# Will this change to a Trainium2 kernel pass its check?

The kernel runs 3 model parts in a row (unet, mamba780, pythia1b) on the 8 cores of one Trainium2 chip. It is written with Tile and Bass and kept as a source tree under src/, which a build step joins into one file. The check builds it, runs it in the instruction-level simulator with the race detector on, and compares the outputs with a reference. The source before the change passes.

## The change

~~~diff
--- a/src/mamba/mix.py
+++ b/src/mamba/mix.py
@@ -3,7 +3,7 @@
 from src.mamba.plan import G_O
 ALU = mybir.AluOpType
 TURN, SUM = (2, 3), (6, 7, 2)
-def turn(k, s, m, soft):
+def turn(k, s, m, soft, faded, fades):
     nc, a = k.nc, k.arena
     T, V, uc, vd, dt, half = nc.tensor, nc.vector, a["ma.uc"], a["ma.vd"], a["ma.dt"], a.half(TURN[m % 2])
     s.act.hold(T, soft[m])
@@ -11,7 +11,9 @@
         s.dve.hold(T, s.values[0])
     for i in range(3):
         ins = T.transpose(out=half[:, 128 * i : 128 * i + 128], in_=uc[:, m, 128 * i : 128 * i + 128], identity=a["ident"][:, :])
-    s.pe.hold(V, s.pe.up(ins))
+    n = s.pe.up(ins)
+    fades(m)
+    s.pe.hold(V, n)
     heads = lambda ap: ap.rearrange("p i (h e) -> p i h e", e=64)
     step = dt[:, :, 2 * m : 2 * m + 2].unsqueeze(3).to_broadcast([128, 3, 2, 64])
     src = half[:, 0:POS].rearrange("p (i c) -> p i c", i=3)
--- a/src/mamba/prep.py
+++ b/src/mamba/prep.py
@@ -30,7 +30,7 @@
         for c in range(10):
             ins = T.transpose(out=a.half(RES)[:, 32 * c : 32 * c + 32], in_=y0[2][96:128, 128 * c : 128 * c + 128], identity=ident[96:128, 96:128])
         kept = s.pe.up(ins)
-        busy(k, s, 8)
+        busy(k, s, 14)
         s.pe.hold(A, turned)
         s.pe.hold(V, turned)
         for b in (0, 1, 2, 3, 4):
--- a/src/mamba/project.py
+++ b/src/mamba/project.py
@@ -1,6 +1,5 @@
 from concourse import mybir
 from src.common.tables import EXP, SILU, SOFTPLUS, preload
-from src.common.warm import busy
 from src.mamba import decay, mix, plan, prep
 from src.mamba.config import GET, IN, POS, PUT, VAL
 ALU = mybir.AluOpType
@@ -29,7 +28,7 @@
             if not scaled:
                 s.dve.hold(V, list(mixed.values())[-2])
                 scale(u)
-                s.dve.chain(V)
+            s.dve.hold(V, freed[len(mixed)])
             s.dve.up(V.tensor_scalar(out=out, in0=u, scalar1=tap(3), scalar2=None, op0=ALU.mult))
             for back in (1, 2, 3):
                 s.dve.chain(V)
@@ -38,8 +37,7 @@
             s.dve.hold(A, mixed[m])
             soft[m] = s.act.up(A.activation(out=uc[:, m, :], in_=acc[:, m, :], func=ACT.Silu))
         def gates(m):
-            scale(sg[:, m, :])
-            s.dve.hold(A)
+            s.dve.hold(A, zs[m])
             gated[m] = s.act.up(A.activation(out=sg[:, m, :], in_=sg[:, m, :], func=ACT.Silu))
         def links():
             s.act.hold(T, soft[GET])
@@ -49,63 +47,67 @@
                 ins = T.matmul(out, lhsT=uc[:, PUT, 128 * i : 128 * i + 128], rhs=uc[:, GET, 128 * i : POS], start=True, stop=True)
             s.pe.hold(A, s.pe.up(ins))
             s.act.up(A.copy(out=link[:, 0:384], in_=b0[:, 0:384]))
-            s.act.hold(V, s.act.up(A.copy(out=link[:, 384:768], in_=b1[:, 0:384])))
+            s.act.up(A.copy(out=link[:, 384:768], in_=b1[:, 0:384]))
+            return s.act.n
         def fades(m):
             for head in (2 * m, 2 * m + 1):
                 faded[head] = s.dve.up(V.tensor_tensor(out=fade[:, head, :], in0=fade[:, head, :], in1=link[:, :], op=ALU.mult))
         def spread(m):
             for head in (2 * m, 2 * m + 1):
                 decay.spread(k, s, head, ready, spent)
-        gated, faded = {}, {}
+        gated, faded, zs = {}, {}, []
         preload(k, SOFTPLUS)
         projected = decay.project(k, s)
         matmuls(wu, 128 * PUT)
-        matmuls(wu, 128 * GET)
         ready = decay.steps(k, s, projected)
         preload(k, EXP)
         keep = prep.scale(k, s)
         split = decay.turn(k, s, decay.sums(k, s, ready))
+        matmuls(wu, 128 * GET)
         keep()
         scale(x[:, 0, :])
+        ready = split()
+        convolve(PUT, True)
         scale(x[:, 1, :])
-        ready = split()
-        for m, sooner in ((0, PUT), (1, GET)):
-            matmuls(wu, 128 * m)
-            convolve(sooner, True)
-            spread(m)
+        matmuls(wu, 0)
+        spread(0)
+        convolve(GET, True)
+        matmuls(wu, 128)
+        spread(1)
         convolve(0)
         matmuls(wu, 256)
+        s.pe.done(wu)
         spread(2)
         convolve(1)
-        convolve(2)
-        s.pe.done(wu)
         preload(k, SILU)
         soften(PUT)
         soften(GET)
+        matmuls(wz, 0)
+        linked = links()
         soften(0)
-        matmuls(wz, 0)
-        gates(0)
+        soften(1)
+        convolve(2)
         matmuls(wz, 128)
-        links()
-        fades(0)
-        mix.turn(k, s, 0, soft)
-        gates(1)
-        soften(1)
-        mix.heads(k, s, 0, faded)
+        scale(sg[:, 0, :])
+        zs.append(freed[-1])
+        s.act.hold(V, linked)
+        mix.turn(k, s, 0, soft, faded, fades)
+        soften(2)
+        scale(sg[:, 1, :])
+        zs.append(freed[-1])
         matmuls(wz, 256)
         s.pe.done(wz, h)
-        fades(1)
-        mix.turn(k, s, 1, soft)
-        mix.gate(k, s, 0, gated)
-        soften(2)
+        mix.heads(k, s, 0, faded)
+        mix.turn(k, s, 1, soft, faded, fades)
         mix.heads(k, s, 1, faded)
-        gates(2)
-        fades(2)
-        mix.turn(k, s, 2, soft)
-        mix.gate(k, s, 1, gated)
+        mix.turn(k, s, 2, soft, faded, fades)
+        scale(sg[:, 2, :])
+        zs.append(freed[-1])
+        for m in range(VAL):
+            gates(m)
         mix.heads(k, s, 2, faded)
-        busy(k, s, 6, PROJ[0])
-        mix.gate(k, s, 2, gated)
+        for m in range(VAL):
+            mix.gate(k, s, m, gated)
         s.pe.owns(a["ma.wdt"], a["ones"], a["ones32"], a["upto"], a["eye"], a["sel"], a["mask"], a["ident"])
         s.act.owns(col)
         s.dve.owns(a["ma.na"], a["ma.per"], a["ma.rs"], a["ma.skip"], a["eye"], R, x, link, col)
--- a/src/schedule.py
+++ b/src/schedule.py
@@ -58,13 +58,14 @@
     unet.attention(k)
     pythia_setup.turn_keys(k, 1)
     warm(k, "warm4", 6)
+    gate(a["un.mixalla"])
+    pythia_load.cache(k, ins)
     unet.finish(k)
     mamba_setup.vectors(k, 7)
     pythia_setup.vectors(k, 7)
     warm(k, "warm5", 9)
     gate(a["y0.3"])
     pythia_load.attention(k, ins, ("w_q", "w_k", "w_v"))
-    pythia_load.cache(k, ins)
     pythia_load.up(k, ins)
     pythia_load.attention(k, ins, ("w_o",))
     mamba.enter(k)
~~~

## Review

The largest hunks of the diff lie in src/mamba/project.py. In that file, how are freed, taps, scale, convolve, matmuls, soften and gates written before the change, and which waits does each of them place?

~~~text
$ cat -n src/mamba/project.py | sed -n '1,80p'
1	from concourse import mybir
2	from src.common.tables import EXP, SILU, SOFTPLUS, preload
3	from src.common.warm import busy
4	from src.mamba import decay, mix, plan, prep
5	from src.mamba.config import GET, IN, POS, PUT, VAL
6	ALU = mybir.AluOpType
7	ACT = mybir.ActivationFunctionType
8	PROJ = (0, 1)
9	def run(k):
10	    nc, a = k.nc, k.arena
11	    T, A, V, col = nc.tensor, nc.scalar, nc.vector, a["ma.col"]
12	    h, wu, wz, R, x, acc, uc, sg, link, fade = (a["ma." + n] for n in ("h", "wu", "wz", "R", "x", "acc", "uc", "sg", "link", "fade"))
13	    with k.sections.open("ma.project") as s:
14	        banks, freed, mixed, soft, spent = [], [], {}, {}, []
15	        def matmuls(w, at):
16	            n = len(banks)
17	            bank = a.bank[PROJ[n % 2]]
18	            if n >= 2:
19	                s.dve.hold(T, freed[n - 2])
20	            for c in range(IN):
21	                ins = T.matmul(bank[:, 0:POS], lhsT=w[:, c, at : at + 128], rhs=h[:, c, :], start=c == 0, stop=c == IN - 1)
22	            banks.append((bank[:, 0:POS], s.pe.up(ins)))
23	        def scale(out):
24	            bank, n = banks[len(freed)]
25	            s.pe.hold(V, n)
26	            freed.append(s.dve.up(V.tensor_tensor(out=out, in0=bank, in1=R[:, :], op=ALU.mult)))
27	        def convolve(m, scaled=False):
28	            u, out, tap = x[:, len(mixed) % 2, :], acc[:, m, :], lambda j: col[:, plan.tap(m, j) : plan.tap(m, j) + 1]
29	            if not scaled:
30	                s.dve.hold(V, list(mixed.values())[-2])
31	                scale(u)
32	                s.dve.chain(V)
33	            s.dve.up(V.tensor_scalar(out=out, in0=u, scalar1=tap(3), scalar2=None, op0=ALU.mult))
34	            for back in (1, 2, 3):
35	                s.dve.chain(V)
36	                mixed[m] = s.dve.up(V.scalar_tensor_tensor(out=out[:, back:], in0=u[:, 0 : POS - back], scalar=tap(3 - back), in1=out[:, back:], op0=ALU.mult, op1=ALU.add))
37	        def soften(m):
38	            s.dve.hold(A, mixed[m])
39	            soft[m] = s.act.up(A.activation(out=uc[:, m, :], in_=acc[:, m, :], func=ACT.Silu))
40	        def gates(m):
41	            scale(sg[:, m, :])
42	            s.dve.hold(A)
43	            gated[m] = s.act.up(A.activation(out=sg[:, m, :], in_=sg[:, m, :], func=ACT.Silu))
44	        def links():
45	            s.act.hold(T, soft[GET])
46	            b0, b1 = a.bank[4], a.bank[5]
47	            s.act.hold(T, spent[-1])
48	            for i, out in enumerate((b0[:, 0:POS], b1[:, 0:256], b1[:, 256:384])):
49	                ins = T.matmul(out, lhsT=uc[:, PUT, 128 * i : 128 * i + 128], rhs=uc[:, GET, 128 * i : POS], start=True, stop=True)
50	            s.pe.hold(A, s.pe.up(ins))
51	            s.act.up(A.copy(out=link[:, 0:384], in_=b0[:, 0:384]))
52	            s.act.hold(V, s.act.up(A.copy(out=link[:, 384:768], in_=b1[:, 0:384])))
53	        def fades(m):
54	            for head in (2 * m, 2 * m + 1):
55	                faded[head] = s.dve.up(V.tensor_tensor(out=fade[:, head, :], in0=fade[:, head, :], in1=link[:, :], op=ALU.mult))
56	        def spread(m):
57	            for head in (2 * m, 2 * m + 1):
58	                decay.spread(k, s, head, ready, spent)
59	        gated, faded = {}, {}
60	        preload(k, SOFTPLUS)
61	        projected = decay.project(k, s)
62	        matmuls(wu, 128 * PUT)
63	        matmuls(wu, 128 * GET)
64	        ready = decay.steps(k, s, projected)
65	        preload(k, EXP)
66	        keep = prep.scale(k, s)
67	        split = decay.turn(k, s, decay.sums(k, s, ready))
68	        keep()
69	        scale(x[:, 0, :])
70	        scale(x[:, 1, :])
71	        ready = split()
72	        for m, sooner in ((0, PUT), (1, GET)):
73	            matmuls(wu, 128 * m)
74	            convolve(sooner, True)
75	            spread(m)
76	        convolve(0)
77	        matmuls(wu, 256)
78	        spread(2)
79	        convolve(1)
80	        convolve(2)
~~~

scale appends a vector count per bank, matmuls alternates PROJ banks 0 and 1 and waits for freed[n-2], and convolve waits for mixed before reusing x. The diff also changes mix.turn. In src/mamba/mix.py, which banks, tiles and counts do turn, heads and gate use?

~~~text
$ cat -n src/mamba/mix.py | sed -n '1,75p'
1	from concourse import mybir
2	from src.mamba.config import POS, SEG, VAL
3	from src.mamba.plan import G_O
4	ALU = mybir.AluOpType
5	TURN, SUM = (2, 3), (6, 7, 2)
6	def turn(k, s, m, soft):
7	    nc, a = k.nc, k.arena
8	    T, V, uc, vd, dt, half = nc.tensor, nc.vector, a["ma.uc"], a["ma.vd"], a["ma.dt"], a.half(TURN[m % 2])
9	    s.act.hold(T, soft[m])
10	    if m == 2:
11	        s.dve.hold(T, s.values[0])
12	    for i in range(3):
13	        ins = T.transpose(out=half[:, 128 * i : 128 * i + 128], in_=uc[:, m, 128 * i : 128 * i + 128], identity=a["ident"][:, :])
14	    s.pe.hold(V, s.pe.up(ins))
15	    heads = lambda ap: ap.rearrange("p i (h e) -> p i h e", e=64)
16	    step = dt[:, :, 2 * m : 2 * m + 2].unsqueeze(3).to_broadcast([128, 3, 2, 64])
17	    src = half[:, 0:POS].rearrange("p (i c) -> p i c", i=3)
18	    s.values.append(s.dve.up(V.tensor_tensor(out=heads(vd[:, :, 128 * m : 128 * m + 128]), in0=heads(src), in1=step, op=ALU.mult)))
19	def heads(k, s, m, faded):
20	    a, T = k.arena, k.nc.tensor
21	    vd, fade = a["ma.vd"], a["ma.fade"]
22	    s.dve.hold(T, max(s.values[m], faded[2 * m + 1]))
23	    for b in (0, 1):
24	        head = 2 * m + b
25	        for i in range(3):
26	            out = a.bank[SUM[m]][64 * b : 64 * b + 64, 128 * i : POS]
27	            ins = T.matmul(out, lhsT=vd[:, i, 64 * head : 64 * head + 64], rhs=fade[:, head, SEG[i] : SEG[i + 1]], start=i == 0, stop=i == 2)
28	    s.sums.append(s.pe.up(ins))
29	def gate(k, s, m, gated):
30	    nc, a = k.nc, k.arena
31	    V, A = nc.vector, nc.scalar
32	    uc, sg, y, y2, yg, col = (a["ma." + n] for n in ("uc", "sg", "y", "y2", "yg", "col"))
33	    s.pe.hold(V, s.sums[m])
34	    s.dve.up(V.scalar_tensor_tensor(out=y2[:, m, :], in0=uc[:, m, :], scalar=a["ma.skip"][:, m : m + 1], in1=a.bank[SUM[m]][:, 0:POS], op0=ALU.mult, op1=ALU.add))
35	    s.dve.chain(V)
36	    s.act.hold(V, gated[m])
37	    n = s.dve.up(V.tensor_tensor(out=y[:, m, :], in0=y2[:, m, :], in1=sg[:, m, :], op=ALU.mult))
38	    s.dve.hold(A, n)
39	    if m < VAL - 1:
40	        s.act.up(A.activation(out=y2[:, m, :], in_=y[:, m, :], func=mybir.ActivationFunctionType.Square))
41	    else:
42	        s.dve.chain(V)
43	        s.dve.up(V.tensor_tensor(out=y2[:, m, :], in0=y[:, m, :], in1=y[:, m, :], op=ALU.mult))
44	    s.act.up(A.activation(out=yg[:, m, :], in_=y[:, m, :], func=mybir.ActivationFunctionType.Copy, scale=col[:, G_O + m : G_O + m + 1]))
~~~

The project.py lines stop at line 80, and the diff moves the gates and adds s.act.n and freed[-1] as wait values. The hold, chain and up methods decide what those mean. In src/common/order.py, what does each emit, and which counts does it drop?

~~~text
$ cat -n src/common/order.py | sed -n '1,75p'
1	from contextlib import contextmanager
2	SETS = 6
3	LINES = ("pe", "act", "dve", "pool", "aux")
4	def views(tensors):
5	    return [t[:] for t in {t.name: t for t in tensors}.values()]
6	class Count:
7	    def __init__(self, tc, name):
8	        self.sem, self.n, self.tensors, self.early = tc.alloc_semaphore(name), 0, [], {}
9	    def up(self, ins, by=1):
10	        ins.then_inc(self.sem, by)
11	        self.n += by
12	        return self.n
13	    def hold(self, engine, n=None):
14	        n = self.n if n is None else n
15	        if n > 0:
16	            engine.wait_ge(self.sem, n)
17	    def owns(self, *tensors):
18	        self.tensors += tensors
19	    def done(self, *tensors):
20	        self.early.setdefault(self.n, []).extend(tensors)
21	    def chain(self, engine):
22	        self.hold(engine)
23	class Section:
24	    def __init__(self, counts):
25	        for c in counts:
26	            c.n, c.tensors, c.early = 0, [], {}
27	        self.pe, self.act, self.dve, self.pool, self.aux = counts
28	        self.rows, self.values, self.sums = [], [], []
29	    def all_own(self, *tensors):
30	        for c in (self.pe, self.act, self.dve, self.pool, self.aux):
31	            if c.n:
32	                c.owns(*tensors)
33	class Sections:
34	    def __init__(self, tc):
35	        self.tc, self.turn = tc, 0
36	        self.sets = [[Count(tc, f"{line}{i}") for line in LINES] for i in range(SETS)]
37	    @contextmanager
38	    def open(self, name):
39	        counts = self.sets[self.turn % SETS]
40	        self.turn += 1
41	        done, s, nc = {}, Section(counts), self.tc.nc
42	        with self.tc.tile_critical(name=name, done=done):
43	            yield s
44	            for c, engine in zip(counts, (nc.tensor, nc.scalar, nc.vector, nc.gpsimd)):
45	                if c.n in c.early and c.tensors:
46	                    c.hold(engine)
47	                    c.up(engine.nop())
48	            for c in counts:
49	                for n, tensors in sorted({**c.early, **({c.n: c.early.get(c.n, []) + c.tensors} if c.n else {})}.items()):
50	                    done[(c.sem, n)] = views(tensors)
~~~

order.py shows chain is a plain wait on the newest count and hold takes any given count; mix.py:22 shows heads waits for max of values and faded. The banks of spread, steps, sums and split are not read yet. In src/mamba/decay.py, which banks and engines do they use, and on which counts do they wait?

~~~text
$ cat -n src/mamba/decay.py | sed -n '1,80p'
1	from concourse import mybir
2	from src.mamba.config import IN, POS, SEG
3	ALU = mybir.AluOpType
4	ACT = mybir.ActivationFunctionType
5	DT, COL, ROW = 2, 3, 2
6	PAIRS = ((4, 5), (6, 7))
7	def project(k, s):
8	    a, T = k.arena, k.nc.tensor
9	    for i in range(3):
10	        for c in range(IN):
11	            ins = T.matmul(a.bank[DT][:, 6 * i : 6 * i + 6], lhsT=a["ma.h"][:, c, 128 * i : 128 * i + 128], rhs=a["ma.wdt"][:, c, :], start=c == 0, stop=c == IN - 1)
12	    return s.pe.up(ins)
13	def steps(k, s, projected):
14	    nc, a = k.nc, k.arena
15	    V, dt, dta = nc.vector, a["ma.dt"], a["ma.dta"]
16	    bank, flat = a.bank[DT], dt[:, :, :].rearrange("p i h -> p (i h)")
17	    s.pe.hold(V, projected)
18	    for i in range(3):
19	        s.dve.up(V.scalar_tensor_tensor(out=dt[:, i, :], in0=bank[:, 6 * i : 6 * i + 6], scalar=a["ma.rs"][:, i : i + 1], in1=a["ma.per"][:, 12:18], op0=ALU.mult, op1=ALU.add))
20	    s.dve.hold(nc.scalar)
21	    s.act.hold(V, s.act.up(nc.scalar.activation(out=flat, in_=flat, func=ACT.Softplus)))
22	    rate, d3 = a["ma.na"][:, :].unsqueeze(1).to_broadcast([128, 3, 6]), a["ma.d3"]
23	    s.dve.up(V.tensor_tensor(out=dta[:, :, :], in0=dt[:, :, :], in1=rate, op=ALU.mult))
24	    s.dve.chain(V)
25	    for term in range(3):
26	        ready = s.dve.up(V.tensor_copy(out=d3[:, :, 6 * term : 6 * term + 6], in_=dta[:, :, :]))
27	        s.dve.chain(V)
28	        if term < 2:
29	            s.dve.up(V.tensor_tensor(out=dta[:, :, :], in0=dta[:, :, :], in1=d3[:, :, 6 * term : 6 * term + 6], op=ALU.subtract))
30	            s.dve.chain(V)
31	    return ready
32	def sums(k, s, ready):
33	    nc, a = k.nc, k.arena
34	    T, V, d3, upto, nrun, col = nc.tensor, nc.vector, a["ma.d3"], a["upto"], a["ma.nrun"], a.bank[COL]
35	    s.dve.hold(T, ready)
36	    for i in range(3):
37	        for r in range(i + 1):
38	            for term in range(3):
39	                lhs = upto[:, :] if r == i else a["ones"][:, :]
40	                ins = T.matmul(col[:, 6 * i : 6 * i + 6], lhsT=lhs, rhs=d3[:, r, 6 * term : 6 * term + 6], start=r == 0 and term == 0, stop=r == i and term == 2)
41	    s.pe.hold(V, s.pe.up(ins))
42	    return s.dve.up(V.tensor_scalar_mul(nrun[:, :, :].rearrange("p i h -> p (i h)"), col[:, 0:18], -1.0))
43	def turn(k, s, ready):
44	    nc, a = k.nc, k.arena
45	    T, V, R3, row = nc.tensor, nc.vector, a["ma.R3"], a.bank[ROW]
46	    s.dve.hold(T, ready)
47	    for i in range(3):
48	        ins = T.transpose(out=row[0:6, 128 * i : 128 * i + 128], in_=a["ma.nrun"][:, i, :], identity=a["eye"][:, :])
49	    n = s.pe.up(ins)
50	    rest, lo, minus = a["ma.run"], a["ma.lo"], row[0:6, 0:POS]
51	    def split():
52	        s.pe.hold(V, n)
53	        s.dve.up(V.tensor_scalar_mul(R3[0:6, :], minus, -1.0))
54	        s.dve.chain(V)
55	        s.dve.up(V.scalar_tensor_tensor(out=rest[:, :], in0=minus, scalar=-1.0, in1=R3[0:6, :], op0=ALU.mult, op1=ALU.subtract))
56	        s.dve.chain(V)
57	        s.dve.up(V.tensor_copy(out=lo[:, :], in_=rest[:, :]))
58	        s.dve.chain(V)
59	        s.dve.up(V.tensor_copy(out=R3[32:38, :], in_=lo[:, :]))
60	        return s.dve.up(V.tensor_tensor(out=R3[64:70, :], in0=rest[:, :], in1=lo[:, :], op=ALU.subtract))
61	    return split
62	def spread(k, s, h, ready, spent):
63	    nc, a = k.nc, k.arena
64	    T, A, R3, sel = nc.tensor, nc.scalar, a["ma.R3"], a["sel"]
65	    s.dve.hold(T, ready)
66	    if h >= 2:
67	        s.act.hold(T, spent[h - 2])
68	    banks = [a.bank[b] for b in PAIRS[h % 2]]
69	    marks = []
70	    for i in range(3):
71	        n, out = POS - 128 * i, banks[0][:, 0:POS] if i == 0 else banks[1][:, 256 * (i - 1) : 256 * (i - 1) + POS - 128 * i]
72	        T.matmul(out, lhsT=sel[:, h, :], rhs=R3[:, 128 * i : POS], start=True, stop=False)
73	        ins = T.matmul(out[:, 0:128], lhsT=a["ident"][:, :], rhs=a["mask"][:, :], start=False, stop=True)
74	        if i != 1:
75	            marks.append(s.pe.up(ins))
76	    for i in range(3):
77	        s.pe.hold(A, marks[min(i, 1)])
78	        src = banks[0][:, 0:POS] if i == 0 else banks[1][:, 256 * (i - 1) : 256 * (i - 1) + POS - 128 * i]
79	        n = s.act.up(A.activation(out=a["ma.fade"][:, h, SEG[i] : SEG[i + 1]], in_=src, func=ACT.Exp, bias=a["ma.nrun"][:, i, h : h + 1], scale=1.0))
80	    spent.append(n)
~~~

The order.py lines showed what hold emits and what done records, but not what keep does. The diff moves the GET matmuls past prep.scale and raises a busy call to 14. In src/mamba/prep.py, which banks and tiles do scale and keep touch, and which waits surround them and busy?

~~~text
$ cat -n src/mamba/prep.py | sed -n '1,80p'
1	from concourse import mybir
2	from src.common.norm import rsqrt
3	from src.common.warm import busy
4	from src.mamba.config import CH, EPS, POS
5	from src.mamba.plan import G_A
6	ALU = mybir.AluOpType
7	ACT = mybir.ActivationFunctionType
8	RES, SCALE = 5, 6
9	CUT = 768
10	def run(k):
11	    nc, a = k.nc, k.arena
12	    T, A, V = nc.tensor, nc.scalar, nc.vector
13	    y0, h, ss, rs, junk, col, res, ident = [a[f"y0.{i}"] for i in range(3)], *(a["ma." + n] for n in ("h", "ss", "rs", "junk", "col", "res")), a["ident"]
14	    with k.sections.open("ma.prep") as s:
15	        def squares(i):
16	            s.act.chain(A)
17	            s.act.up(A.activation(out=junk[:, 0:CUT], in_=y0[i][:, 0:CUT], func=ACT.Square, accum_out=ss[:, i, 0:1]))
18	            s.act.chain(A)
19	            s.act.up(A.activation(out=junk[:, 0:256], in_=y0[i][:, 0:256], func=ACT.Square, accum_out=ss[:, i, 1:2]))
20	            x = y0[i][:, CUT:1280]
21	            s.dve.chain(V)
22	            s.dve.up(V.scalar_tensor_tensor(out=junk[:, CUT:1280], in0=x, scalar=1.0, in1=x, op0=ALU.mult, op1=ALU.mult, accum_out=ss[:, i, 2:3]))
23	        for i in range(3):
24	            for c in range(10):
25	                at = 384 * (c % 2) + 128 * i
26	                ins = T.transpose(out=a.half(c // 2)[:, at : at + 128], in_=y0[i][:, 128 * c : 128 * c + 128], identity=ident[:, :])
27	            turned = s.pe.up(ins)
28	            if i < 2:
29	                squares(i)
30	        for c in range(10):
31	            ins = T.transpose(out=a.half(RES)[:, 32 * c : 32 * c + 32], in_=y0[2][96:128, 128 * c : 128 * c + 128], identity=ident[96:128, 96:128])
32	        kept = s.pe.up(ins)
33	        busy(k, s, 8)
34	        s.pe.hold(A, turned)
35	        s.pe.hold(V, turned)
36	        for b in (0, 1, 2, 3, 4):
37	            for c in (2 * b, 2 * b + 1):
38	                src = a.half(b)[:, 384 * (c % 2) : 384 * (c % 2) + POS]
39	                for t in (c, c + 10) if c < 2 else (c,):
40	                    gain = col[:, G_A + t : G_A + t + 1]
41	                    if b in (0, 2, 3):
42	                        s.dve.up(V.tensor_scalar(out=h[:, t, :], in0=src, scalar1=gain, scalar2=None, op0=ALU.mult))
43	                    else:
44	                        s.act.up(A.activation(out=h[:, t, :], in_=src, func=ACT.Copy, scale=gain))
45	        s.act.done(h)
46	        s.dve.done(h)
47	        squares(2)
48	        s.act.hold(V)
49	        s.dve.chain(V)
50	        s.dve.up(V.tensor_reduce(out=rs[:, :], in_=ss[:, :, :], axis=mybir.AxisListType.X, op=ALU.add))
51	        s.dve.hold(nc.gpsimd)
52	        rsqrt(k, s, rs[:, :], rs[:, :], EPS, 1.0 / CH)
53	        s.pool.done(rs)
54	        s.pe.hold(V, kept)
55	        tail = a.half(RES)[:, 0:320].rearrange("p (c t) -> p c t", t=32)
56	        s.dve.up(V.tensor_copy(out=res[:, 0:10, :], in_=tail[:, :, 8:32]))
57	        s.dve.up(V.tensor_copy(out=res[:, 10:12, :], in_=tail[:, 0:2, 8:32]))
58	        s.dve.owns(res, junk, ss)
59	        for c in (s.pe, s.act, s.dve):
60	            c.owns(*y0, *a.bank[0:6])
61	        s.pe.owns(ident)
62	        s.act.owns(col, junk, ss)
63	        s.dve.owns(col)
64	def scale(k, s):
65	    nc, a = k.nc, k.arena
66	    V, T, dg, rs = nc.vector, nc.tensor, a["ma.dg"], a["ma.rs"]
67	    for i in range(3):
68	        n = s.dve.up(V.tensor_scalar(out=dg[:, i, :], in0=a["eye"][:, :], scalar1=rs[:, i : i + 1], scalar2=None, op0=ALU.mult))
69	    s.dve.hold(T, n)
70	    for i in range(3):
71	        ins = T.matmul(a.bank[SCALE][:, 128 * i : 128 * i + 128], lhsT=a["ones32"][:, :], rhs=dg[:, i, :], start=True, stop=True)
72	    n = s.pe.up(ins)
73	    def evacuate():
74	        s.pe.hold(V, n)
75	        s.dve.up(V.tensor_copy(out=a["ma.R"][:, :], in_=a.bank[SCALE][:, 0:POS]))
76	        s.dve.chain(V)
77	    return evacuate
78	def wrap(k):
79	    with k.sections.open("ma.wrap") as s:
80	        for i in range(3):
~~~

The mix.py and order.py lines did not show where the tiles lie. The diff reorders writers of x, acc, uc, sg, link, fade and y2. Where in src/ are the ma tiles placed, and where are they named?

~~~text
$ grep -rnE '"ma\.|ma\.(x|acc|uc|sg|link|fade|vd|y2|yg)|def half|def busy|def preload' src
src/mamba/mix.py:8:    T, V, uc, vd, dt, half = nc.tensor, nc.vector, a["ma.uc"], a["ma.vd"], a["ma.dt"], a.half(TURN[m % 2])
src/mamba/mix.py:21:    vd, fade = a["ma.vd"], a["ma.fade"]
src/mamba/mix.py:32:    uc, sg, y, y2, yg, col = (a["ma." + n] for n in ("uc", "sg", "y", "y2", "yg", "col"))
src/mamba/mix.py:34:    s.dve.up(V.scalar_tensor_tensor(out=y2[:, m, :], in0=uc[:, m, :], scalar=a["ma.skip"][:, m : m + 1], in1=a.bank[SUM[m]][:, 0:POS], op0=ALU.mult, op1=ALU.add))
src/mamba/tail.py:14:    T, V, y2, yg, wo, ones, pay = nc.tensor, nc.vector, a["ma.y2"], a["ma.yg"], a["ma.wo"], a["ones"], a["ma.pay"]
src/mamba/tail.py:16:    with k.sections.open("ma.partial") as s:
src/mamba/tail.py:33:    T, V, pays, tot, xp, res = nc.tensor, nc.vector, a["ma.pays"], a["ma.tot"], a["xp"], a["ma.res"]
src/mamba/tail.py:35:    with k.sections.open("ma.finish") as s:
src/mamba/tail.py:48:        mid = a["ma.mid"]
src/mamba/layer.py:14:    gather(k.tc, (a["ma.pays"][:, :, :].bitcast(words), a["ma.pay"][:, :].bitcast(words), "R p n -> S p R n", None))
src/mamba/layer.py:19:    part, total = a["ma.part"][:, :, :, :].rearrange("p s i c -> p (s i c)"), a["ma.sum"][:, :, :].rearrange("p i c -> p (i c)")
src/mamba/layer.py:24:    gather(k.tc, (a["ma.y1"][:, :, :], a["ma.y1s"][:, :, :], "R p i c -> S p i (R c)", None), stream="y1")
src/mamba/layer.py:26:    k.nc.sync.dma_start(out=outs[1][:, :].rearrange("(i p) c -> p i c", p=128), in_=k.arena["ma.y1"][:, :, :])
src/mamba/decay.py:11:            ins = T.matmul(a.bank[DT][:, 6 * i : 6 * i + 6], lhsT=a["ma.h"][:, c, 128 * i : 128 * i + 128], rhs=a["ma.wdt"][:, c, :], start=c == 0, stop=c == IN - 1)
src/mamba/decay.py:15:    V, dt, dta = nc.vector, a["ma.dt"], a["ma.dta"]
src/mamba/decay.py:19:        s.dve.up(V.scalar_tensor_tensor(out=dt[:, i, :], in0=bank[:, 6 * i : 6 * i + 6], scalar=a["ma.rs"][:, i : i + 1], in1=a["ma.per"][:, 12:18], op0=ALU.mult, op1=ALU.add))
src/mamba/decay.py:22:    rate, d3 = a["ma.na"][:, :].unsqueeze(1).to_broadcast([128, 3, 6]), a["ma.d3"]
src/mamba/decay.py:34:    T, V, d3, upto, nrun, col = nc.tensor, nc.vector, a["ma.d3"], a["upto"], a["ma.nrun"], a.bank[COL]
src/mamba/decay.py:45:    T, V, R3, row = nc.tensor, nc.vector, a["ma.R3"], a.bank[ROW]
src/mamba/decay.py:48:        ins = T.transpose(out=row[0:6, 128 * i : 128 * i + 128], in_=a["ma.nrun"][:, i, :], identity=a["eye"][:, :])
src/mamba/decay.py:50:    rest, lo, minus = a["ma.run"], a["ma.lo"], row[0:6, 0:POS]
src/mamba/decay.py:64:    T, A, R3, sel = nc.tensor, nc.scalar, a["ma.R3"], a["sel"]
src/mamba/decay.py:79:        n = s.act.up(A.activation(out=a["ma.fade"][:, h, SEG[i] : SEG[i + 1]], in_=src, func=ACT.Exp, bias=a["ma.nrun"][:, i, h : h + 1], scale=1.0))
src/mamba/project.py:11:    T, A, V, col = nc.tensor, nc.scalar, nc.vector, a["ma.col"]
src/mamba/project.py:12:    h, wu, wz, R, x, acc, uc, sg, link, fade = (a["ma." + n] for n in ("h", "wu", "wz", "R", "x", "acc", "uc", "sg", "link", "fade"))
src/mamba/project.py:13:    with k.sections.open("ma.project") as s:
src/mamba/project.py:109:        s.pe.owns(a["ma.wdt"], a["ones"], a["ones32"], a["upto"], a["eye"], a["sel"], a["mask"], a["ident"])
src/mamba/project.py:111:        s.dve.owns(a["ma.na"], a["ma.per"], a["ma.rs"], a["ma.skip"], a["eye"], R, x, link, col)
src/mamba/project.py:113:        s.all_own(acc, uc, sg, fade, *(a["ma." + n] for n in ("dt", "dta", "d3", "dg", "nrun", "R3", "run", "lo", "vd", "y", "y2", "yg")), *a.bank)
src/mamba/setup.py:8:    columns.turn(k, "ma.columns", a["ma.rows"], ROWS, a["ma.col"], bank)
src/mamba/setup.py:9:    per, na, skip, head = a["ma.per"], a["ma.na"], a["ma.skip"], a["ma.head"]
src/mamba/setup.py:10:    with k.sections.open("ma.heads") as s:
src/mamba/setup.py:27:    with k.sections.open("ma.blank") as s:
src/mamba/setup.py:28:        R3 = k.arena["ma.R3"]
src/mamba/rows.py:9:    T, A, yg, wo, part = nc.tensor, nc.scalar, a["ma.yg"], a["ma.wo"], a["ma.part"]
src/mamba/rows.py:26:    P, tot, total, y1s = nc.gpsimd, a["ma.tot"], a["ma.sum"], a["ma.y1s"]
src/mamba/rows.py:27:    with k.sections.open("ma.y1") as s:
src/mamba/plan.py:8:    a.pack("w1", 0, ("ma.wu", [128, IN, MINE + 256], BF16), ("ma.wz", [128, IN, MINE], BF16), ("ma.h", [128, IN, POS], BF16))
src/mamba/plan.py:9:    a.pack("w2", 0, ("ma.wdt", [128, IN, 6], BF16), ("ma.wo", [128, VAL, 1536], BF16))
src/mamba/plan.py:12:        ("ma.rows", [ROWS, 128], BF16), ("ma.col", [128, ROWS], F32), ("ma.head", [1, 18], BF16), ("ma.per", [128, 18], F32), ("ma.skip", [128, 3], F32), ("ma.na", [128, 6], F32),
(67 lines in all)
~~~

The project.py and mix.py lines did not bear on the schedule hunk, which moves pythia_load.cache forward under gate(a["un.mixalla"]). Where are mixalla, the gate helper and the cache load defined and used in src/?

~~~text
$ grep -rnE 'mixall|def gate|gate\(|def cache|kcache|vcache|cache\(' src
src/mamba/mix.py:29:def gate(k, s, m, gated):
src/mamba/project.py:40:        def gates(m):
src/mamba/project.py:99:        mix.gate(k, s, 0, gated)
src/mamba/project.py:105:        mix.gate(k, s, 1, gated)
src/mamba/project.py:108:        mix.gate(k, s, 2, gated)
src/pythia/load.py:13:def cache(k, ins):
src/schedule.py:36:    gate(a["un.H0b1"])
src/schedule.py:43:    gate(a["un.H1b1"])
src/schedule.py:55:    gate(a["un.H0b1"])
src/schedule.py:65:    gate(a["y0.3"])
src/schedule.py:67:    pythia_load.cache(k, ins)
src/unet/layer.py:23:    third, slots = a["un.mixall3"][:, :, :].rearrange("p g (h n) -> p (g h) n", h=2), "R p n -> S p R n"
src/unet/layer.py:24:    pair = lambda t: (a[f"un.mixall{t}"][:, :, :], a[f"un.mixs{t}"][:, :], slots, None)
src/unet/plan.py:28:        ("un.mixalla", [128, 8, 256], BF16), ("un.mixallb", [128, 8, 128], BF16), ("un.mixallc", [128, 8, 128], BF16), *((f"un.y0s{i}", [128, 160], BF16) for i in range(4)),
src/unet/plan.py:39:        ("un.mixall3", [64, 4, POS], BF16),
src/unet/out.py:6:    every, mixall3, wo, wo3 = [a["un.mixall" + t] for t in "aabc"], a["un.mixall3"], a["un.wo"], a["un.wo3"]
src/unet/out.py:15:                ins = T.matmul(bank[i][:, 0:160], lhsT=mixall3[:, g, 128 * i : 128 * i + 128], rhs=wo3[:, g, :], start=False, stop=g == 3)
src/unet/out.py:25:        s.pe.owns(*every[1:], mixall3, wo, wo3, a["un.x1"], a["ident"], *bank[0:4])
~~~

decay.py shows spread on banks 4 to 7, held by ready and spent; links waits for spent[-1]. The mixalla grep gives un.mixalla at src/unet/plan.py:28 and the gate calls in src/schedule.py. What is gate, and what stands between attention and the old place of pythia_load.cache?

~~~text
$ cat -n src/schedule.py | sed -n '1,80p'
1	from src.common import consts
2	from src.common.kit import Kit
3	from src.common.warm import busy, warm
4	from src.mamba import layer as mamba
5	from src.mamba import load as mamba_load
6	from src.mamba import plan as mamba_plan
7	from src.mamba import setup as mamba_setup
8	from src.pythia import layer as pythia
9	from src.pythia import load as pythia_load
10	from src.pythia import plan as pythia_plan
11	from src.pythia import setup as pythia_setup
12	from src.unet import layer as unet
13	from src.unet import load as unet_load
14	from src.unet import plan as unet_plan
15	from src.unet import setup as unet_setup
16	def place(a):
17	    unet_plan.place(a)
18	    mamba_plan.weights(a)
19	    mamba_plan.place(a)
20	    pythia_plan.weights(a)
21	    pythia_plan.place(a)
22	def run(tc, ins, outs):
23	    k = Kit(tc)
24	    a, gate = k.arena, k.stream.after
25	    place(a)
26	    unet_load.first(k, ins)
27	    unet_load.conv(k, ins, "un.w1", "unet_w_c1")
28	    consts.build(k)
29	    unet_setup.pads(k)
30	    pythia_setup.blank(k)
31	    unet_load.vectors(k, ins)
32	    unet_load.columns(k, ins)
33	    mamba_load.vectors(k, ins)
34	    unet.enter(k)
35	    pythia_load.vectors(k, ins)
36	    gate(a["un.H0b1"])
37	    unet_load.conv(k, ins, "un.w2", "unet_w_c2")
38	    unet_load.attention(k, ins)
39	    consts.scan(k)
40	    unet_setup.spread(k, 7, 0, 3)
41	    warm(k, "warm1", 8)
42	    unet.conv1(k)
43	    gate(a["un.H1b1"])
44	    pythia_load.keys(k, ins, 0)
45	    pythia_load.keys(k, ins, 1)
46	    unet_load.output(k, ins)
47	    mamba_load.steps(k, ins)
48	    unet_setup.columns(k)
49	    unet_setup.spread(k, 6, 3, 4)
50	    warm(k, "warm2", 6)
51	    unet.conv2(k)
52	    pythia_setup.turn_keys(k, 0)
53	    unet_setup.cut(k)
54	    warm(k, "warm3", 2)
55	    gate(a["un.H0b1"])
56	    mamba_load.inputs(k, ins)
57	    mamba_load.outputs(k, ins)
58	    unet.attention(k)
59	    pythia_setup.turn_keys(k, 1)
60	    warm(k, "warm4", 6)
61	    unet.finish(k)
62	    mamba_setup.vectors(k, 7)
63	    pythia_setup.vectors(k, 7)
64	    warm(k, "warm5", 9)
65	    gate(a["y0.3"])
66	    pythia_load.attention(k, ins, ("w_q", "w_k", "w_v"))
67	    pythia_load.cache(k, ins)
68	    pythia_load.up(k, ins)
69	    pythia_load.attention(k, ins, ("w_o",))
70	    mamba.enter(k)
71	    mamba.body(k)
72	    pythia_load.down(k, ins, 0)
73	    pythia_load.down(k, ins, 1)
74	    mamba.share(k)
75	    mamba.reduce(k)
76	    tc.no_sync_barrier()
77	    unet.store(k, outs)
78	    pythia.enter(k, lambda s, part: busy(k, s, (3, 8)[part]))
79	    pythia.project(k)
80	    mamba.rows_out(k)
~~~

The same grep gives the cache load at src/pythia/load.py:13, now issued before unet.finish and the two vectors calls. Which tiles does cache fill?

~~~text
$ cat -n src/pythia/load.py | sed -n '1,50p'
1	from src.pythia.config import B, EARLY, UP
2	from src.pythia.plan import VECTORS, at
3	def vectors(k, ins):
4	    a, rows, turn = k.arena, k.arena["py.rows"], k.arena["py.turn"]
5	    todo = [(rows, rows[at(n)[0] : at(n)[1], :], ins["pythia1b_" + n][:].rearrange("(t p) -> t p", p=128)) for n, _ in VECTORS]
6	    for i, n in enumerate(("cos", "sin")):
7	        col = ins["pythia1b_" + n][:, :].rearrange("o n -> n o")
8	        todo += [(turn, turn[32 * b : 32 * b + 32, i : i + 1], col) for b in (0, 1)]
9	    k.stream.group("py.vec", todo, k.nc.scalar)
10	def keys(k, ins, half):
11	    raw, at = k.arena[f"py.raw{half}"], B // 2 * half
12	    k.stream.load("py.raw", [(raw, raw[:, :, :], ins["pythia1b_k_past"][at : at + B // 2, 0, :, :].rearrange("b s e -> s b e"))])
13	def cache(k, ins):
14	    v = k.arena["py.v"]
15	    k.stream.load("py.v", [(v, v[:, :, :], ins["pythia1b_v_past"][:, 0, :, :].rearrange("b s e -> s b e"))])
16	def attention(k, ins, names):
17	    a = k.arena
18	    tiles = lambda n: ins["pythia1b_" + n][:, :].rearrange("(t p) n -> p t n", p=128)
19	    for n in names:
20	        w = a["py." + n.replace("_", "")]
21	        k.stream.load("py." + n, [(w, w[:, :, :], tiles(n))])
22	def up(k, ins):
23	    w = k.arena["py.wup"]
24	    k.stream.load("py.wup", [(w, w[:, :, :], ins["pythia1b_w_up"][:, :].rearrange("(t p) n -> p t n", p=128))])
25	def down(k, ins, part):
26	    w, rows = k.arena[f"py.wdown{part}"], ins["pythia1b_w_down"][:, :].rearrange("(t p) n -> p t n", p=128)
27	    k.stream.load("py.wdown", [(w, w[:, :, :], rows[:, slice(EARLY, UP) if part else slice(0, EARLY), :])])
~~~

The ma tile grep named src/mamba/plan.py:8, 9 and 12, with a.pack placing wu, wz and h in w1. The early cache load and the wu release depend on who shares each slot. Which packs and placements stand in src/?

~~~text
$ grep -rnE '\.pack\(|\.place\(|def (pack|half|place|busy|warm|__getitem__)|"(py|pa)\.[kv][a-z_]*"|"y0|"ma\.(x|acc|uc|y|y2|yg|sg|fade|link|R)",' src
src/mamba/rows.py:32:            y0 = a[f"y0.{i}"]
src/mamba/plan.py:8:    a.pack("w1", 0, ("ma.wu", [128, IN, MINE + 256], BF16), ("ma.wz", [128, IN, MINE], BF16), ("ma.h", [128, IN, POS], BF16))
src/mamba/plan.py:9:    a.pack("w2", 0, ("ma.wdt", [128, IN, 6], BF16), ("ma.wo", [128, VAL, 1536], BF16))
src/mamba/plan.py:10:    a.pack(
src/mamba/plan.py:14:def place(a):
src/mamba/plan.py:15:    at = a.pack("u", 32768, ("ma.junk", [128, 1280], BF16), ("ma.dg", [128, 3, 128], F32), ("ma.R", [128, POS], F32), ("ma.x", [128, 2, POS], F32))
src/mamba/plan.py:16:    at = a.pack("u", at, ("ma.acc", [128, VAL + 2, POS], F32))
src/mamba/plan.py:17:    at = a.pack("u", at, ("ma.uc", [128, VAL + 2, POS], BF16), ("ma.sg", [128, VAL, POS], BF16), ("ma.vd", [128, 3, MINE], BF16), ("ma.link", [128, 768], BF16))
src/mamba/plan.py:18:    at = a.pack("u", at, ("ma.fade", [128, 6, 768], BF16), ("ma.y", [128, VAL, POS], BF16), ("ma.y2", [128, VAL, POS], BF16), ("ma.yg", [128, VAL, POS], BF16))
src/mamba/plan.py:19:    a.pack(
src/mamba/plan.py:26:    a.pack("u", 32768, ("ma.part", [128, 8, 3, 192], BF16), ("ma.sum", [128, 3, 192], BF16), ("ma.y1s", [128, 3, 192], BF16))
src/mamba/plan.py:27:    a.pack("u", 32768 + 2560 + 1536 + 1536 + 3072 + 7680, ("ma.y1", [128, 3, 1536], BF16))
src/mamba/prep.py:13:    y0, h, ss, rs, junk, col, res, ident = [a[f"y0.{i}"] for i in range(3)], *(a["ma." + n] for n in ("h", "ss", "rs", "junk", "col", "res")), a["ident"]
src/mamba/prep.py:81:            y0 = k.arena[f"y0.{i}"]
src/pythia/setup.py:32:    T, A, V, raw, keys = nc.tensor, nc.scalar, nc.vector, a[f"py.raw{part}"], a["py.keys"]
src/pythia/plan.py:12:    a.pack("w3", 0, *((f"py.{n}", [128, IN, HEAD], BF16) for n in ("wq", "wk", "wv")), ("py.wo", [128, PART, 2048], BF16))
src/pythia/plan.py:13:    a.pack("kv", 0, ("py.keys", [128, PART, B, PAST], BF16), ("py.v", [128, B, HEAD], BF16))
src/pythia/plan.py:14:    a.pack("w3", 0, *((f"py.raw{i}", [128, B // 2, HEAD], BF16) for i in (0, 1)))
src/pythia/plan.py:15:    a.pack("u", 0, ("py.wup", [128, IN, 1024], BF16))
src/pythia/plan.py:16:    a.pack("w1", 0, ("py.wdown0", [128, EARLY, 2048], BF16), ("py.wdown1", [128, UP - EARLY, 2048], BF16))
src/pythia/plan.py:17:    a.pack(
src/pythia/plan.py:21:def place(a):
src/pythia/plan.py:23:    a.pack(
src/pythia/plan.py:25:        ("py.x2", [128, 12, B], BF16), ("py.mean", [128, B], F32), ("py.var", [128, B], F32), ("py.c", [128, IN, B], F32), ("py.cm", [128, IN, B], F32),
src/pythia/plan.py:26:        ("py.ha", [128, IN, B], BF16), ("py.hm", [128, IN, B], BF16), ("py.q", small, BF16), ("py.k", small, BF16), ("py.vn", small, F32), ("py.kq", small, F32),
src/pythia/plan.py:31:    a.pack("w2", 0, ("py.all", [128, 8, IN * B], BF16))
src/pythia/plan.py:32:    a.pack("kv", 0, ("py.rowsout", [B, 2048], BF16))
src/pythia/attend.py:10:    q, key, keys, v = a["py.q"], a["py.k"], a["py.keys"], a["py.v"]
src/pythia/attend.py:57:        up(V.tensor_tensor(out=t[:, :, :], in0=a["py.vn"][:, :, :], in1=share, op=ALU.mult))
src/pythia/attend.py:63:        s.dve.owns(q, key, a["py.vn"], t, ident)
src/pythia/load.py:9:    k.stream.group("py.vec", todo, k.nc.scalar)
src/pythia/load.py:14:    v = k.arena["py.v"]
src/pythia/load.py:15:    k.stream.load("py.v", [(v, v[:, :, :], ins["pythia1b_v_past"][:, 0, :, :].rearrange("b s e -> s b e"))])
src/pythia/qkv.py:9:    T, A, V, ha, q, key, vn, rope, col = nc.tensor, nc.scalar, nc.vector, a["py.ha"], a["py.q"], a["py.k"], a["py.vn"], a["rope"], a["py.col"]
src/schedule.py:16:def place(a):
src/schedule.py:17:    unet_plan.place(a)
src/schedule.py:19:    mamba_plan.place(a)
src/schedule.py:21:    pythia_plan.place(a)
src/schedule.py:65:    gate(a["y0.3"])
src/common/warm.py:1:def warm(k, name, count, bank=7):
(57 lines in all)
~~~

schedule.py shows gate is k.stream.after and that unet.attention precedes the new gate; py.v is packed in kv after py.keys at src/pythia/plan.py:13. The u tenants of src/mamba/plan.py were partly printed. Who packs kv, where is after defined, and how does busy in src/common/warm.py loop?

~~~text
$ grep -rnE '"kv"|def (after|load|group|gather|busy)|class (Stream|Arena)|self\.(after|gate|guard|last)|range\(count|range\(n\)|bank=7|engine\.(wait|dma)|"un\.mixs|mixalla|every\[' src
src/pythia/plan.py:13:    a.pack("kv", 0, ("py.keys", [128, PART, B, PAST], BF16), ("py.v", [128, B, HEAD], BF16))
src/pythia/plan.py:32:    a.pack("kv", 0, ("py.rowsout", [B, 2048], BF16))
src/pythia/finish.py:15:                ins = T.matmul(a.bank[SUM[h]][:, 0:HALF], lhsT=ident[:, :], rhs=every[:, r, cols], start=r == 0, stop=r == 7)
src/common/warm.py:1:def warm(k, name, count, bank=7):
src/common/warm.py:4:def busy(k, s, count, bank=7):
src/common/warm.py:6:    for _ in range(count):
src/common/arena.py:14:    ("kv", 24576),
src/common/arena.py:26:class Arena:
src/common/stream.py:3:class Stream:
src/common/stream.py:5:        self.tc, self.nc, self.turn, self.gate = tc, tc.nc, 0, None
src/common/stream.py:7:    def after(self, tensor):
src/common/stream.py:8:        self.gate = tensor
src/common/stream.py:10:        if self.gate is not None:
src/common/stream.py:11:            self.nc.sync.keepalive_nop([self.nc.sync.lower_ap(self.gate[:])])
src/common/stream.py:12:        self.gate = None
src/common/stream.py:14:    def load(self, name, rows):
src/common/stream.py:18:            done = {(sem, 16): [tensor[:]] + ([self.gate[:]] if self.gate is not None else [])}
src/common/stream.py:21:    def group(self, name, rows, queue=None):
src/common/stream.py:24:        tensors = [r[0] for r in rows] + ([self.gate] if queue is None and self.gate is not None else [])
src/common/order.py:16:            engine.wait_ge(self.sem, n)
src/common/exchange.py:4:def gather(tc, *parts, stream=None):
src/unet/layer.py:24:    pair = lambda t: (a[f"un.mixall{t}"][:, :, :], a[f"un.mixs{t}"][:, :], slots, None)
src/unet/layer.py:25:    gather(tc, pair("a"), pair("b"), (third, a["un.mixs3"][:, :], slots, None), pair("c"))
src/unet/plan.py:28:        ("un.mixalla", [128, 8, 256], BF16), ("un.mixallb", [128, 8, 128], BF16), ("un.mixallc", [128, 8, 128], BF16), *((f"un.y0s{i}", [128, 160], BF16) for i in range(4)),
src/unet/plan.py:38:        ("un.mixsa", [128, 256], BF16), ("un.mixsb", [128, 128], BF16), ("un.mixsc", [128, 128], BF16), ("un.mixs3", [64, 256], BF16),
src/unet/attend.py:75:        after = {3: (a["un.mixsa"], pair, (0, 1)), 5: (a["un.mixsb"], pair, (2,)), 7: (a["un.mixs3"], third, (0, 1)), 9: (a["un.mixsc"], pair, (3,))}
src/unet/out.py:12:                T.matmul(bank[i][:, 0:160], lhsT=every[i][:, r, mine], rhs=wo[:, r, :], start=False, stop=False)
src/unet/out.py:25:        s.pe.owns(*every[1:], mixall3, wo, wo3, a["un.x1"], a["ident"], *bank[0:4])
src/build.py:158:def load(name):
~~~

kv has its pack lines only in src/pythia/plan.py; busy loops with bank 7 as its default, the rest of its body unseen. stream.py:7-18 issues a keepalive_nop on the gate tile from the sync queue and lists the tile in the load's done map. Where do un.wo, the w1 and w2 tiles and the sync queue stand?

~~~text
$ grep -rnE '"(w1|w2)",|"un\.w[a-z0-9]*"|tile_critical|nc\.sync|self\.gate|stream\.(load|group)|remote|collective|H0b1"' src
src/mamba/layer.py:26:    k.nc.sync.dma_start(out=outs[1][:, :].rearrange("(i p) c -> p i c", p=128), in_=k.arena["ma.y1"][:, :, :])
src/mamba/plan.py:8:    a.pack("w1", 0, ("ma.wu", [128, IN, MINE + 256], BF16), ("ma.wz", [128, IN, MINE], BF16), ("ma.h", [128, IN, POS], BF16))
src/mamba/plan.py:9:    a.pack("w2", 0, ("ma.wdt", [128, IN, 6], BF16), ("ma.wo", [128, VAL, 1536], BF16))
src/mamba/load.py:21:    k.stream.load("ma.wdt", [(w, w[:, :, :], wide(ins, "w_dt"))])
src/mamba/load.py:29:    k.stream.load("ma.wo", [(w, w[:, :, :], wide(ins, "w_o"))])
src/pythia/plan.py:16:    a.pack("w1", 0, ("py.wdown0", [128, EARLY, 2048], BF16), ("py.wdown1", [128, UP - EARLY, 2048], BF16))
src/pythia/plan.py:31:    a.pack("w2", 0, ("py.all", [128, 8, IN * B], BF16))
src/pythia/load.py:9:    k.stream.group("py.vec", todo, k.nc.scalar)
src/pythia/load.py:12:    k.stream.load("py.raw", [(raw, raw[:, :, :], ins["pythia1b_k_past"][at : at + B // 2, 0, :, :].rearrange("b s e -> s b e"))])
src/pythia/load.py:15:    k.stream.load("py.v", [(v, v[:, :, :], ins["pythia1b_v_past"][:, 0, :, :].rearrange("b s e -> s b e"))])
src/pythia/load.py:21:        k.stream.load("py." + n, [(w, w[:, :, :], tiles(n))])
src/pythia/load.py:24:    k.stream.load("py.wup", [(w, w[:, :, :], ins["pythia1b_w_up"][:, :].rearrange("(t p) n -> p t n", p=128))])
src/pythia/load.py:27:    k.stream.load("py.wdown", [(w, w[:, :, :], rows[:, slice(EARLY, UP) if part else slice(0, EARLY), :])])
src/schedule.py:27:    unet_load.conv(k, ins, "un.w1", "unet_w_c1")
src/schedule.py:36:    gate(a["un.H0b1"])
src/schedule.py:37:    unet_load.conv(k, ins, "un.w2", "unet_w_c2")
src/schedule.py:55:    gate(a["un.H0b1"])
src/common/kit.py:12:        self.pid, self.apid = nc.sync.partition_id(), nc.scalar.partition_id()
src/common/arena.py:11:    ("w1", 33792),
src/common/arena.py:12:    ("w2", 9376),
src/common/stream.py:5:        self.tc, self.nc, self.turn, self.gate = tc, tc.nc, 0, None
src/common/stream.py:8:        self.gate = tensor
src/common/stream.py:10:        if self.gate is not None:
src/common/stream.py:11:            self.nc.sync.keepalive_nop([self.nc.sync.lower_ap(self.gate[:])])
src/common/stream.py:12:        self.gate = None
src/common/stream.py:13:        return self.nc.sync
src/common/stream.py:18:            done = {(sem, 16): [tensor[:]] + ([self.gate[:]] if self.gate is not None else [])}
src/common/stream.py:19:            with self.tc.tile_critical(name=f"{name}{self.turn}", done=done):
src/common/stream.py:24:        tensors = [r[0] for r in rows] + ([self.gate] if queue is None and self.gate is not None else [])
src/common/stream.py:25:        with self.tc.tile_critical(name=name, done={(sem, 16 * len(rows)): views(tensors)}):
src/common/order.py:42:        with self.tc.tile_critical(name=name, done=done):
src/common/exchange.py:5:    with tc.collective(replica_groups=GROUPS, shared_outs=[p[0] for p in parts], sems=len(parts), stream=stream) as cc:
src/common/exchange.py:6:        counts = [cc.remote_dma_broadcast_einops(dst, src, remote_sem=sem, repeat=pattern, sizes=sizes) for sem, (dst, src, pattern, sizes) in zip(cc.sems, parts)]
src/common/exchange.py:11:    with tc.collective(replica_groups=GROUPS, shared_outs=[p[0] for p in parts], shared_ins=[p[1] for p in parts], sems=len(parts), stream=stream) as cc:
src/common/exchange.py:12:        counts = [cc.remote_dma_broadcast_einops(dst, src, remote_sem=sem, reduce=pattern, op=AluOpType.add) for sem, (dst, src, pattern) in zip(cc.sems, parts)]
src/unet/layer.py:14:    conv.run(k, "un.conv1", both(k, 0), a["un.w1"], a["un.cbb1"], None, a["un.y"], 2, 1, True)
src/unet/layer.py:18:    conv.run(k, "un.conv2", both(k, 1), a["un.w2"], a["un.cbb2"], a["un.x"], a["un.x1"], 3, 0, False)
src/unet/layer.py:32:        k.nc.sync.dma_start(out=outs[0][128 * i : 128 * i + 128, :], in_=k.arena[f"y0.{i}"][:, 0:1280])
src/unet/setup.py:39:    wk, wq, wv = (a["un.w" + n] for n in "kqv")
src/unet/setup.py:42:        up(V.tensor_copy(out=a["un.w3"][:, :, 0:64], in_=wk[:, :, third]))
(55 lines in all)
~~~

The last lines gave the sync queue, stream.py:10-13 and 18-19, and the w1 and w2 sizes, but no slot for un.wo or py.v's predecessors, so the early load stays partly open. The body of busy is unread too. Does the changed kernel pass the check?

## Verdict

1. The change reorders ma.project, splits scale, gate and link waits, raises busy to 14 and loads py.v earlier.
2. PROJ banks: project.py:18-19 needs freed[n-2] first. n=4 needs freed[2] from convolve(0), n=5 freed[3] from convolve(1), n=6 freed[4] from convolve(2), n=7 freed[5] from the first sg scale. Each is emitted earlier, so no cycle or missing index appears.
3. x: convolve k waits for freed[k], its own scale, and line 30 still guards reuse. Closed.
4. Bank 6 holds R's source until keep (prep.py:73-76). spread waits for the later ready (decay.py:65). Closed.
5. link and fade: links waits for spent[-1], so its copies follow every Exp. Vector waits for linked before fades. heads waits for max(values, faded) at mix.py:22, and fades precedes the value multiply. Closed.
6. Bank 2: turn(2) waits for values[0], and heads(2) for values[2]. Closed.
7. sg: gates waits for zs[m], and mix.gate for gated[m]. wz 256 is issued before the last scale. Closed.
8. py.v: plan.py:13 puts it after py.keys in kv, whose packs are both in pythia/plan.py. stream.py:7-18 lists un.mixalla, the gate tile, in the load's done map. The slot of un.wo was not read. Open, weighed unlikely. The body of busy is also open, likely harmless on bank 7.

Forecast: passes.

## The check

~~~text
tile_stack_unet_mamba780_pythia1b.py: 43 modules, 1760 lines
Relative error of output 0 in the simulator: 3.511e-03
Relative error of output 1 in the simulator: 5.477e-03
Relative error of output 2 in the simulator: 5.969e-03
1 passed
~~~

## What the pass rests on

The check passed with errors of 3.511e-03 to 5.969e-03, so the forecast answer holds. The wait on linked is the one placed anew for the split link copies. Without it, does the race detector report link, or does another wait order the read?

links used to end with vector's wait for the scalar copies into ma.link; the change returns that count and waits for it just before mix.turn(0). fades(0) then reads link on vector. The wait in scale(sg[:, 0, :]) is for the tensor engine's wz matmuls, which do not wait for the link copies. Without the wait on linked, nothing orders the copies into link before the fade multiplies of fades(0), so a race on ma.link should be reported.

~~~diff
--- a/src/mamba/project.py
+++ b/src/mamba/project.py
@@ -90,7 +90,6 @@
         matmuls(wz, 128)
         scale(sg[:, 0, :])
         zs.append(freed[-1])
-        s.act.hold(V, linked)
         mix.turn(k, s, 0, soft, faded, fades)
         soften(2)
         scale(sg[:, 1, :])
~~~

The build likely succeeds, and the race detector should stop the run with a RaceCondition between the scalar copy into ma.link and the vector multiply of fades(0) in src/mamba/project.py.

~~~text
tile_stack_unet_mamba780_pythia1b.py: 43 modules, 1759 lines
E   concourse.bass_interp.WorkerRaceCondition: Worker process crashed during simulation: 1 (exit code 1), 2 (exit code 1), 3 (exit code 1), 4 (exit code 1), 5 (exit code 1), 6 (exit code 1), 7 (exit code 1), 8 (exit code 1)
E   Worker 1 raised bass_rust.RaceCondition: Single-core race (core 0)
E   READ(timed_kernel/ma_link_217) without proper synchronization with prior op WRITE(timed_kernel/ma_link_217) which is Activation instruction #84, but this READ is only synchronized with Activation instructions through #75.
E   Prior Instruction I-2134 : ACT TensorCopy wait:S[load0]>=64 out=[dt.bfloat16@timed_kernel/ma_link_217_set:[[768, 128], [1, 384]]] in=[dt.float32@bank4_set:[[512, 128], [1, 384]]]  update:S[act2]++1 layer=timed_kernel
E   Current Instruction I-2170 : DVE TensorTensor wait:S[load0]>=64 out=[dt.bfloat16@timed_kernel/ma_fade_218_set:[[4608, 128], [1, 768]]] in=[dt.bfloat16@timed_kernel/ma_fade_218_set:[[4608, 128], [1, 768]], dt.bfloat16@timed_kernel/ma_link_217_set:[[768, 128], [1, 768]]] op=AluOpType.mult  update:S[dve2]++1 layer=timed_kernel
E   Prior WRITE AP: PhysicalAccessPattern(ap=[[768, 128], [1, 384]], offset=0, dtype=dt.bfloat16, dynamic_ap_info=None, memref='timed_kernel/ma_link_217', memsetref='timed_kernel/ma_link_217_set', shape_register=None, bass_ap=None)
E   Current READ AP: PhysicalAccessPattern(ap=[[768, 128], [1, 768]], offset=0, dtype=dt.bfloat16, dynamic_ap_info=None, memref='timed_kernel/ma_link_217', memsetref='timed_kernel/ma_link_217_set', shape_register=None, bass_ap=None)
E   Shadow view of prior WRITE:1410
E   Shadow view of current READ:1422
E   Prior Instruction Traceback:
E     File "test_sim_stack_unet_mamba780_pythia1b.py", line 1161, in test_tile_stack_unet_mamba780_pythia1b
E       _rtest()
E     File "test_sim_stack_unet_mamba780_pythia1b.py", line 867, in test_tile_stack_unet_mamba780_pythia1b
E       _ret = tile_stack_unet_mamba780_pythia1b_kernel(tc, ins, outs)
E     File "src/main.py:16, in tile_stack_unet_mamba780_pythia1b_kernel
E       schedule__run(tc, ins, outs)
E     File "src/schedule.py:72, in schedule__run
E       mamba_layer__body(k)
E     File "src/mamba/layer.py:9, in mamba_layer__body
E       mamba_project__run(k)
E     File "src/mamba/project.py:86, in mamba_project__run
E       linked = links()
E     File "src/mamba/project.py:49, in links
E       s.act.up(A.copy(out=link[:, 0:384], in_=b0[:, 0:384]))
E   Current Instruction Traceback:
E     File "test_sim_stack_unet_mamba780_pythia1b.py", line 1161, in test_tile_stack_unet_mamba780_pythia1b
E       _rtest()
E     File "test_sim_stack_unet_mamba780_pythia1b.py", line 867, in test_tile_stack_unet_mamba780_pythia1b
E       _ret = tile_stack_unet_mamba780_pythia1b_kernel(tc, ins, outs)
E     File "src/main.py:16, in tile_stack_unet_mamba780_pythia1b_kernel
E       schedule__run(tc, ins, outs)
E     File "src/schedule.py:72, in schedule__run
E       mamba_layer__body(k)
E     File "src/mamba/layer.py:9, in mamba_layer__body
E       mamba_project__run(k)
E     File "src/mamba/project.py:93, in mamba_project__run
E       mamba_mix__turn(k, s, 0, soft, faded, fades)
E     File "src/mamba/mix.py:15, in mamba_mix__turn
E       fades(m)
E     File "src/mamba/project.py:54, in fades
E       faded[head] = s.dve.up(V.tensor_tensor(out=fade[:, head, :], in0=fade[:, head, :], in1=link[:, :], op=mamba_project__ALU.mult))
E   caused by RuntimeError: in instruction I-2170: OpDebugInfo(OpDebugInfoData { op_name: None, tensorizer_id: None, filename: Some("tile_stack_unet_mamba780_pythia1b.py"), lineno: Some(559), bass_funcname: Some("mamba_project__run.<locals>.fades"), kernel_name: Some("test_tile_stack_unet_mamba780_pythia1b:timed_kernel"), 
E   (The other workers' errors are in this exception's `raised`, and on stderr.)
1 failed
~~~

## Why

In the changed src/mamba/project.py, links() returns the scalar engine's count after both copies into ma.link, and s.act.hold(V, linked) makes the vector engine wait for it before mix.turn(0) calls fades(0). With that line removed, worker 1 raised a RaceCondition: the vector multiply at line 54 read ma.link while synchronized with Activation instructions only through #75, and the copy at line 49 was #84. The run isolates this wait alone; the PROJ bank order through freed, the zs waits before gates, the earlier py.v load and the longer busy passed together with it and were not tested singly. The kernel passed, before and after the change, where vector waited for the link copies before the first fade multiply, whether inside links() or after it, and raced where that wait was missing.

Read before the verdict: src/mamba/project.py:1-80, src/mamba/mix.py:1-75, src/common/order.py:1-75, src/mamba/decay.py:1-80, src/mamba/prep.py:1-80, src/schedule.py:1-80, src/pythia/load.py:1-50.
